# Will this change to a Trainium2 kernel pass its check?

The kernel runs 3 model parts in a row (gptneo, yuan, nllbd) on the 8 cores of one Trainium2 chip. It is written with Tile and Bass and kept as a source tree under src/, which a build step joins into one file. The check builds it, runs it in the instruction-level simulator with the race detector on, and compares the outputs with a reference. The source before the change passes.

## The change

~~~diff
--- a/src/common/consts.py
+++ b/src/common/consts.py
@@ -9,7 +9,7 @@
         self.mask = place("mask", [P, P], BF16, 768)
         self.ones = place("ones", [P, P], BF16, 1024)
         nc.vector.memset(self.ones[:], 1.0)
-        self.block = place("block", [P, 4], FP32, 2080)
+        self.block = place("block", [P, 8], FP32, 2080)
         self.minus_half = place("minus_half", [P, 1], FP32, 2048)
         self.spare = place("spare", [P, 1], FP32, 3136)
         nc.vector.memset(self.minus_half[:], -0.5)
@@ -20,5 +20,5 @@
         nc = env.nc
         nc.gpsimd.memset(self.mask[:], 0.0)
         nc.gpsimd.affine_select(out=self.mask[:], in_=self.mask[:], compare_op=ALU.is_ge, fill=MASKED, base=0, pattern=[[-1, P]], channel_multiplier=1)
-        nc.vector.tensor_reduce(out=self.block[:], in_=self.eye32[:].rearrange("p (c s) -> p c s", c=4), axis=AX.X, op=ALU.add)
+        nc.vector.tensor_reduce(out=self.block[:], in_=self.eye32[:].rearrange("p (c s) -> p c s", c=8), axis=AX.X, op=ALU.add)
 
--- a/src/gptneo/hand.py
+++ b/src/gptneo/hand.py
@@ -43,7 +43,7 @@
         turned = env.arena.bank(f"neo_out{h}", 6 + h, [P, CORES, P], BF16)
         for r in range(CORES):
             nc.tensor.transpose(turned[:, r, :], stream_block(gath, r, h), env.consts.eye[:])
-        evac.copy(nc, "act" if h else "dve", whole[:, h, :, :], turned[:])
+        evac.copy(nc, "act", whole[:, h, :, :], turned[:])
     return whole
 def store(env, whole):
     return env.nc.sync.dma_start(out=env.outs[0][:, :], in_=whole[:].rearrange("p h r n -> p (h r n)"))
--- a/src/schedule.py
+++ b/src/schedule.py
@@ -20,7 +20,7 @@
 from src.yuan import keys, rope, scores, soft, values
 from src.yuan import project as yuan_project
 from src.yuan import weights as yuan_weights
-from src.yuan.config import HEADS, KEY_PIECES, PIECES, STAGES
+from src.yuan.config import HEADS, KEY_PIECES, OCTS, PIECES, STAGES
 from src.yuan.plan import PLAN as YUAN
 ALL = {ENGINE.SP, ENGINE.PE, ENGINE.Activation, ENGINE.DVE, ENGINE.Pool}
 def run(tc, ins, outs):
@@ -58,7 +58,7 @@
     trig = rope.angles(env, yuan, second)
     output_bias = weights.residual_biases(env, nllbd, second)
     yuan_project.fold_gain(env, second, qkv, 0, 16)
-    env.warm.spin(84)
+    env.warm.spin(50)
     small = yuan("small")
     by_head, turned = [], 0
     def turn(n):
@@ -71,7 +71,7 @@
             turned += 1
             if len(stages) < KEY_PIECES:
                 stages.append(yuan_weights.load_keys(env, yuan, len(stages)))
-    own, gath = neo_hand.settle(env, neo, got, second, parts)
+    own, gath = own_gath = neo_hand.settle(env, neo, got, second, parts)
     turn(9)
     banks = yuan_project.banks(env)
     rstd = yuan_project.scale(env, gath, small)
@@ -93,16 +93,14 @@
     weights.load(env, nllbd, tiles, "w_a", "wo")
     own_scores = soft.own_scores(env, yuan, q, k, small)
     p, diag = soft.weights(env, yuan, scores.by_sequence(env, yuan, raw), own_scores, small)
-    pz = soft.turn(env, yuan, p)
+    spread, pz = soft.turn(env, p), yuan("pz")
+    soft.spread(env, pz, spread, 0, OCTS // 4)
+    soft.spread(env, pz, spread, OCTS // 4, OCTS)
     mix = values.bank(env)
     for g in range(PIECES):
         values.piece(env, mix, vals[g], pz, g)
         if g == 0:
             values.new_position(env, mix, v_new, diag)
-        if g == PIECES // 2:
-            whole = neo_hand.output(env, neo, gath)
-        if g >= PIECES - 4:
-            env.warm.spin(2)
     mixT = values.finish(env, yuan, mix)
     part = yuan_hand.project(env, yuan, mixT, wo, 0)
     got = yuan_hand.scatter(env, yuan, part, 0)
@@ -114,7 +112,8 @@
     yuan_hand.settle(env, got, own, mine, 0)
     gath = yuan_gath = yuan_hand.announce(env, yuan, got, own, mine)
     center.subtract(env, mid, mean)
-    env.warm.spin(18)
+    whole = neo_hand.output(env, neo, own_gath[1])
+    env.warm.spin(6)
     raw = attend.banks(env, "a", P)
     attend.masks(env, raw, env.consts.mask[:])
     out = project.product(env, gath, mid, "a", (0, 1, 4))
@@ -135,11 +134,12 @@
     memT = nllbd("memT")
     for i in range(SB):
         memory.turn(env, nllbd, tiles, i, memT)
+    kcT = memory.keys(env, nllbd, tiles, memT, second.col("nllbd_b_ck"))
     mid = center.gains(env, nllbd, second, tiles, "c")
     x, gath = hand.settle(env, nllbd, got, base, "a")
     mean, bias = fold("c", mid)
     center.subtract(env, mid, mean)
-    kcT = memory.keys(env, nllbd, tiles, memT, second.col("nllbd_b_ck"))
+    vc = memory.values(env, nllbd, tiles, memT)
     out = project.product(env, gath, mid, "c", (0,))
     small, arrived = project.scale(env, nllbd, gath, "c")
     base = hand.base(env, nllbd, x[:], output_bias["c"], "c")
@@ -150,7 +150,7 @@
     raw = attend.banks(env, "c", SB * P)
     attend.scores(env, raw, qT, kcT)
     p = attend.soft(env, nllbd, raw, small, "c")
-    vc = memory.values(env, nllbd, tiles, memT)
+    env.warm.spin(6)
     mixT = attend.mixed(env, nllbd, p, [vc[:, i, :] for i in range(SB)], second.col("nllbd_b_cv"), "c")
     part = hand.project(env, nllbd, "c", lambda n: [(mixT[:], tiles["wco"][:, n * 512 : (n + 1) * 512])])
     got = hand.scatter(env, nllbd, part, "c")
--- a/src/yuan/config.py
+++ b/src/yuan/config.py
@@ -20,11 +20,12 @@
 KEY_PIECES = HEADS * PAST // POSITIONS
 STAGES = 8
 PASSING, SHORT = 7, 1024
-RUN = 4
-BLOCKS = 4
+RUN = 8
+SEQUENCES = 4
+BLOCKS = SEQUENCES * HEADS
 ROWS = P // BLOCKS
-QUADS = P * HEADS // BLOCKS
-PIECE = 4
-PIECES = QUADS // PIECE
+OCTS = P // SEQUENCES
+PIECE = 2
+PIECES = OCTS // PIECE
 QKV_PIECE = 4
 
--- a/src/yuan/plan.py
+++ b/src/yuan/plan.py
@@ -1,6 +1,6 @@
 from src.common.arena import KB
 from src.common.kinds import BF16, CORES, FP32, P
-from src.yuan.config import BLOCKS, E, HE, HEADS, KD, KEY_PIECES, PAST, PIECE, PIECES, POSITIONS, QKV_PIECE, QUADS, RUN, STAGES
+from src.yuan.config import BLOCKS, E, HE, HEADS, KD, KEY_PIECES, PAST, PIECE, PIECES, POSITIONS, QKV_PIECE, OCTS, RUN, STAGES
 PLAN = {
     "cos": ([P, 64], FP32, "const", 2368),
     "sin": ([P, 64], FP32, "const", 2624),
@@ -13,7 +13,7 @@
     "qT": ([P, P, HEADS], BF16, "act", 5 * KB + 512),
     "scores": ([P, HEADS, P], FP32, "act", 6 * KB),
     "p": ([P, HEADS, PAST], BF16, "act", 7 * KB),
-    "pz": ([P, QUADS, RUN, BLOCKS], BF16, "act", 8 * KB + 512),
+    "pz": ([P, OCTS, RUN, BLOCKS], BF16, "act", 20 * KB),
     "diag": ([P, HEADS, P], BF16, "act", 10 * KB + 512),
     "mixT": ([P, HEADS, P], BF16, "act", 11 * KB),
     "small": ([P, 32], FP32, "act", 11 * KB + 512),
--- a/src/yuan/soft.py
+++ b/src/yuan/soft.py
@@ -1,6 +1,6 @@
 from src.common.kinds import ACT, ALU, AX, BF16, P
 from src.common.softmax import exponentials, normalise, row_shift
-from src.yuan.config import BLOCKS, HEADS, QUADS, ROWS, RUN, SCALE
+from src.yuan.config import HEADS, ROWS, RUN, SCALE, SEQUENCES
 def own_scores(env, place, q, k, small):
     mine, scratch = small[:, 2:4], place("scratch")
     for h in range(HEADS):
@@ -26,18 +26,20 @@
     for h in range(HEADS):
         nc.gpsimd.tensor_scalar(out=diag[:, h, :], in0=env.consts.eye32[:], scalar1=mine[:, h : h + 1], scalar2=None, op0=ALU.mult)
     return p, diag
-def turn(env, place, p):
-    pz = place("pz")
+def turn(env, p):
     turned = env.arena.bank("yuan_p_turned", 4, [P, RUN, P], BF16)
     runs = p[:].rearrange("b h (s j) -> b j (h s)", j=RUN)
-    for j in range(RUN):
-        for u in range(2):
-            env.nc.tensor.transpose(turned[u * P // 2 : (u + 1) * P // 2, j, :], runs[:, j, :], env.consts.eye[:])
-    rows = turned[:].rearrange("p j (q u) -> p q j u", u=2)
-    for u in range(2):
-        wide = rows[:, :, :, u].unsqueeze(3).to_broadcast([P, QUADS, RUN, HEADS])
-        mine = env.consts.block[:, u * HEADS : (u + 1) * HEADS].unsqueeze(1).unsqueeze(1).to_broadcast([P, QUADS, RUN, HEADS])
-        env.nc.vector.tensor_tensor(out=pz[:, :, :, u * HEADS : (u + 1) * HEADS], in0=wide, in1=mine, op=ALU.mult)
-    assert BLOCKS * ROWS == P
-    return pz
+    rows = HEADS * ROWS
+    for u in range(SEQUENCES):
+        for j in range(RUN):
+            env.nc.tensor.transpose(turned[u * rows : (u + 1) * rows, j, :], runs[:, j, :], env.consts.eye[:])
+    return turned
+def spread(env, pz, turned, first, last):
+    n = last - first
+    rows = turned[:].rearrange("p j (q u) -> p q j u", u=SEQUENCES)
+    for u in range(SEQUENCES):
+        cut = slice(u * HEADS, (u + 1) * HEADS)
+        wide = rows[:, first:last, :, u].unsqueeze(3).to_broadcast([P, n, RUN, HEADS])
+        mine = env.consts.block[:, cut].unsqueeze(1).unsqueeze(1).to_broadcast([P, n, RUN, HEADS])
+        env.nc.vector.tensor_tensor(out=pz[:, first:last, :, cut], in0=wide, in1=mine, op=ALU.mult)
 
--- a/src/yuan/values.py
+++ b/src/yuan/values.py
@@ -6,11 +6,11 @@
 def piece(env, mix, vals, pz, g):
     out = mix[:].rearrange("p b h -> p (b h)")
     for q in range(PIECE):
-        quad = g * PIECE + q
+        at = g * PIECE + q
         for j in range(RUN):
             first = g == 0 and q == 0 and j == 0
             last = g == PIECES - 1 and q == PIECE - 1 and j == RUN - 1
-            env.nc.tensor.matmul(out[:, quad * BLOCKS : (quad + 1) * BLOCKS], lhsT=vals[:, q, j, :], rhs=pz[:, quad, j, :], start=first, stop=last, skip_group_check=True)
+            env.nc.tensor.matmul(out[:, at * BLOCKS : (at + 1) * BLOCKS], lhsT=vals[:, q, j, :], rhs=pz[:, at, j, :], start=first, stop=last, skip_group_check=True)
 def new_position(env, mix, v_new, diag):
     for h in range(HEADS):
         env.nc.tensor.matmul(mix[:, :, h], lhsT=v_new[:, h, :], rhs=diag[:, h, :], start=False, stop=False, skip_group_check=True)
--- a/src/yuan/weights.py
+++ b/src/yuan/weights.py
@@ -1,5 +1,5 @@
 from src.common.kinds import P
-from src.yuan.config import HEADS, KD, PAST, PASSING, PIECE, POSITIONS, QKV_PIECE, RUN, SHORT
+from src.yuan.config import HEADS, KD, PAST, PASSING, PIECE, POSITIONS, QKV_PIECE, RUN, SEQUENCES, SHORT
 def load_qkv(env, place):
     chunks = []
     for i in range(KD // QKV_PIECE):
@@ -20,7 +20,8 @@
     return env.stream.load(tile, (tile[:], src), run=SHORT if g < PASSING else None)
 def load_values(env, place, g):
     tile = place(f"vals{g}")
-    src = env.ins["yuan_v_past"][g * PIECE * 2 : (g + 1) * PIECE * 2]
-    src = src.rearrange("(q u) h (s j) e -> (u h s) q (j e)", u=2, j=RUN)
+    n = PIECE * SEQUENCES
+    src = env.ins["yuan_v_past"][g * n : (g + 1) * n]
+    src = src.rearrange("(q u) h (s j) e -> (u h s) q (j e)", u=SEQUENCES, j=RUN)
     return env.stream.load(tile, (tile[:].rearrange("p q j e -> p q (j e)"), src))
 
~~~

## Review

The diff moves pz to act offset 20 KB, changes the yuan value layout and moves neo_hand.output, memory.keys and memory.values within src/schedule.py. Which calls stand around these moved lines before the change, and in what order are the tiles loaded and used?

~~~text
$ cat -n src/schedule.py | sed -n '28,107p'
28	        env = Env(tc, ins, outs, Arena(sbuf, psum))
29	        env.stream, env.exchange = Stream(env), Exchange(env)
30	        with tc.manual_schedule(engines=ALL):
31	            layers(env)
32	def layers(env):
33	    nc = env.nc
34	    neo, yuan, nllbd = (Placer(env.arena, name, plan) for name, plan in (("neo", NEO), ("yuan", YUAN), ("nllbd", NLLBD)))
35	    x = neo("x")
36	    env.stream.load(x, (x[:], env.ins["gptneo_x"][:, :]))
37	    first, second = Table(env, "first", 0, 5), Table(env, "second", 1024, 5)
38	    first.add("gptneo_g_m", "gptneo_b_m", "gptneo_b_up")
39	    second.add("gptneo_b_down", "yuan_g_a", "yuan_cos", "yuan_sin")
40	    for block in COLUMNS:
41	        second.add(f"nllbd_g_{block}", f"nllbd_b_{block}", *(f"nllbd_{b}" for b in BIASES[block]))
42	    second.add("nllbd_b_ck", "nllbd_b_cv", "nllbd_b_o", "nllbd_b_co", "nllbd_b_down")
43	    first.load()
44	    ups, downs = neo_weights.load_up(env, neo), neo_weights.load_down(env, neo, second.as_load())
45	    qkv = yuan_weights.load_qkv(env, yuan)
46	    env.consts, env.warm = Consts(env), Warm(env)
47	    pid = nc.gpsimd.partition_id()
48	    xn = neo_norm.scales(env, neo, x)
49	    first.turn(halves=False)
50	    hT = neo_norm.turn(env, neo, first, xn)
51	    env.consts.later(env)
52	    hidT = neo_up.run(env, neo, first, hT, ups)
53	    stages = [yuan_weights.load_keys(env, yuan, g) for g in range(STAGES)]
54	    part = neo_down.run(env, neo, hidT, downs)
55	    got = neo_hand.scatter(env, neo, part)
56	    second.turn()
57	    parts = neo_hand.own_parts(env, neo, x, second, pid)
58	    trig = rope.angles(env, yuan, second)
59	    output_bias = weights.residual_biases(env, nllbd, second)
60	    yuan_project.fold_gain(env, second, qkv, 0, 16)
61	    env.warm.spin(84)
62	    small = yuan("small")
63	    by_head, turned = [], 0
64	    def turn(n):
65	        nonlocal turned
66	        for _ in range(n):
67	            h = turned // (KEY_PIECES // HEADS)
68	            if h == len(by_head):
69	                by_head.append(yuan(f"keys{h}"))
70	            keys.turn(env, by_head[h], stages[turned], turned)
71	            turned += 1
72	            if len(stages) < KEY_PIECES:
73	                stages.append(yuan_weights.load_keys(env, yuan, len(stages)))
74	    own, gath = neo_hand.settle(env, neo, got, second, parts)
75	    turn(9)
76	    banks = yuan_project.banks(env)
77	    rstd = yuan_project.scale(env, gath, small)
78	    yuan_project.blocks(env, banks, gath, qkv, 0, 16)
79	    turn(2)
80	    held = rope.tiles(yuan)
81	    q = rope.rotate(env, held, banks[0], rstd, trig, 0)
82	    v_new = yuan_project.new_values(env, yuan, banks[1], rstd)
83	    turn(3)
84	    qT = rope.turn_queries(env, yuan, q)
85	    k = rope.rotate(env, held, banks[0], rstd, trig, 1)
86	    raw = scores.banks(env)
87	    scores.head(env, raw, by_head[0], qT, 0)
88	    turn(2)
89	    wo = yuan_weights.load_out(env, yuan)
90	    vals = [yuan_weights.load_values(env, yuan, g) for g in range(PIECES)]
91	    scores.head(env, raw, by_head[1], qT, 1)
92	    tiles = {}
93	    weights.load(env, nllbd, tiles, "w_a", "wo")
94	    own_scores = soft.own_scores(env, yuan, q, k, small)
95	    p, diag = soft.weights(env, yuan, scores.by_sequence(env, yuan, raw), own_scores, small)
96	    pz = soft.turn(env, yuan, p)
97	    mix = values.bank(env)
98	    for g in range(PIECES):
99	        values.piece(env, mix, vals[g], pz, g)
100	        if g == 0:
101	            values.new_position(env, mix, v_new, diag)
102	        if g == PIECES // 2:
103	            whole = neo_hand.output(env, neo, gath)
104	        if g >= PIECES - 4:
105	            env.warm.spin(2)
106	    mixT = values.finish(env, yuan, mix)
107	    part = yuan_hand.project(env, yuan, mixT, wo, 0)
~~~

Lines 61-107 give the order: neo settle, key turns, soft.weights, soft.turn, the value pieces and neo_hand.output with neo gath inside the loop. The diff delays that output past yuan_hand.announce and moves memory.keys and memory.values; which calls stand between, up to the end of the layers?

~~~text
$ cat -n src/schedule.py | sed -n '106,180p'
106	    mixT = values.finish(env, yuan, mix)
107	    part = yuan_hand.project(env, yuan, mixT, wo, 0)
108	    got = yuan_hand.scatter(env, yuan, part, 0)
109	    mid = center.gains(env, nllbd, second, tiles, "a")
110	    part = yuan_hand.project(env, yuan, mixT, wo, 1)
111	    fold = lambda block, mid: (center.means(env, nllbd, mid, block), center.biases(env, nllbd, second, tiles, block))
112	    mean, bias = fold("a", mid)
113	    mine = yuan("own")
114	    yuan_hand.settle(env, got, own, mine, 0)
115	    gath = yuan_gath = yuan_hand.announce(env, yuan, got, own, mine)
116	    center.subtract(env, mid, mean)
117	    env.warm.spin(18)
118	    raw = attend.banks(env, "a", P)
119	    attend.masks(env, raw, env.consts.mask[:])
120	    out = project.product(env, gath, mid, "a", (0, 1, 4))
121	    small, arrived = project.scale(env, nllbd, gath, "a")
122	    rest = part
123	    base = hand.base(env, nllbd, mine[:, 0, :], output_bias["a"], "a")
124	    env.stream.hold(arrived)
125	    weights.load(env, nllbd, tiles, "mem", "wck", "wcv", "w_c")
126	    held = project.scaled(env, nllbd, out, small, "a")
127	    qT = attend.turn(env, nllbd, "qT_a", held[:, 0, :], bias[:, 0:1], 5, "dve")
128	    kT = attend.turn(env, nllbd, "kT_a", held[:, 1, :], bias[:, 1:2], 6, "act")
129	    attend.scores(env, raw, qT, kT, masked=True)
130	    p = attend.soft(env, nllbd, raw, small, "a")
131	    env.warm.spin(8)
132	    mixT = attend.mixed(env, nllbd, p, [held[:, 2, :]], bias[:, 2:3], "a")
133	    part = hand.project(env, nllbd, "a", lambda n: [(mixT[:], tiles["wo"][:, n * 512 : (n + 1) * 512])])
134	    got = hand.scatter(env, nllbd, part, "a")
135	    memT = nllbd("memT")
136	    for i in range(SB):
137	        memory.turn(env, nllbd, tiles, i, memT)
138	    mid = center.gains(env, nllbd, second, tiles, "c")
139	    x, gath = hand.settle(env, nllbd, got, base, "a")
140	    mean, bias = fold("c", mid)
141	    center.subtract(env, mid, mean)
142	    kcT = memory.keys(env, nllbd, tiles, memT, second.col("nllbd_b_ck"))
143	    out = project.product(env, gath, mid, "c", (0,))
144	    small, arrived = project.scale(env, nllbd, gath, "c")
145	    base = hand.base(env, nllbd, x[:], output_bias["c"], "c")
146	    env.stream.hold(arrived)
147	    weights.load(env, nllbd, tiles, "wco", "w_m", "down")
148	    held = project.scaled(env, nllbd, out, small, "c")
149	    qT = attend.turn(env, nllbd, "qT_c", held[:, 0, :], bias[:, 0:1], 4, "dve")
150	    raw = attend.banks(env, "c", SB * P)
151	    attend.scores(env, raw, qT, kcT)
152	    p = attend.soft(env, nllbd, raw, small, "c")
153	    vc = memory.values(env, nllbd, tiles, memT)
154	    mixT = attend.mixed(env, nllbd, p, [vc[:, i, :] for i in range(SB)], second.col("nllbd_b_cv"), "c")
155	    part = hand.project(env, nllbd, "c", lambda n: [(mixT[:], tiles["wco"][:, n * 512 : (n + 1) * 512])])
156	    got = hand.scatter(env, nllbd, part, "c")
157	    mid = center.gains(env, nllbd, second, tiles, "m")
158	    mean = center.means(env, nllbd, mid, "m")
159	    env.warm.spin(6)
160	    x, gath = hand.settle(env, nllbd, got, base, "c")
161	    bias = center.biases(env, nllbd, second, tiles, "m")
162	    center.subtract(env, mid, mean)
163	    env.warm.spin(14)
164	    out = project.product(env, gath, mid, "m", (0, 1))
165	    small, arrived = project.scale(env, nllbd, gath, "m")
166	    base = hand.base(env, nllbd, x[:], output_bias["m"], "m")
167	    late = yuan_hand.scatter(env, yuan, rest, 1)
168	    wait_for(env.tc, neo_hand.store(env, whole).ins, arrived, "out_0 leaves the DMA engines to the exchange")
169	    held = project.scaled(env, nllbd, out, small, "m")
170	    hidT = hidden.turn(env, nllbd, held, bias)
171	    part = hand.project(env, nllbd, "m", lambda n: [(hidT[:, c, :], tiles["down"][:, c, n * 512 : (n + 1) * 512]) for c in range(4)])
172	    got = hand.scatter(env, nllbd, part, "m")
173	    first = yuan_hand.output(env, yuan, yuan_gath)
174	    yuan_hand.settle(env, late, own, mine, 1)
175	    rest = yuan_hand.gather_rest(env, yuan, mine)
176	    yuan_hand.store(env, first, rest)
177	    env.warm.spin(10)
178	    hand.finish(env, nllbd, got, base)
~~~

Lines 109-118 and 135-153 show the new neighbours of output, keys and values, among them center.gains, attend.banks, project.product. Open hazards: PSUM banks 6 and 7 of neo_out, the bank of memory.values, bytes of pz at 20 KB, lifetime of neo gath. Which banks does every arena.bank call in src take?

~~~text
$ grep -rnE '\.bank\(|def (bank|banks|claim|place)|\bBANK' src
src/gptneo/down.py:6:    banks = [env.arena.bank(f"neo_y{n}", 2 + n, [P, 4, P]) for n in range(4)]
src/gptneo/norm.py:20:        turned = env.arena.bank(f"neo_turned{i}", 6 + i, [P, 8, P], BF16)
src/gptneo/hand.py:24:    total = env.arena.bank("neo_total", 0, [P, HALVES, P])
src/gptneo/hand.py:25:    turned = env.arena.bank("neo_own_turned", 1, [P, HALVES, P])
src/gptneo/hand.py:43:        turned = env.arena.bank(f"neo_out{h}", 6 + h, [P, CORES, P], BF16)
src/gptneo/up.py:5:    banks = [env.arena.bank(f"neo_pre{i}", i, [P, 4, P], FP32) for i in range(2)]
src/nllbd/hand.py:14:        y = env.arena.bank(f"nllbd_y_{block}{n}", n, [P, 4, P])
src/nllbd/hand.py:27:    total = env.arena.bank(f"nllbd_total_{block}", 2, [P, P])
src/nllbd/hand.py:31:    turned = env.arena.bank(f"nllbd_own_{block}", 3, [P, P])
src/nllbd/hand.py:38:    total = env.arena.bank("nllbd_total_m", 2, [P, P])
src/nllbd/project.py:11:    outs = [env.arena.bank(f"nllbd_proj_{block}{i}", bank, [P, n]) for i, bank in enumerate(banks)]
src/nllbd/memory.py:5:    turned = env.arena.bank(f"nllbd_mem{i}", 6 + i % 2, [P, KD, P], BF16)
src/nllbd/memory.py:11:    raw = env.arena.bank("nllbd_kc", 6, [HE, SOURCE])
src/nllbd/memory.py:18:    raw = env.arena.bank("nllbd_vc", 7, [P, SB, HE])
src/nllbd/weights.py:9:    raw = env.arena.bank("nllbd_res", 5, [P, 3, P])
src/nllbd/prepare.py:14:    banks = [env.arena.bank(f"nllbd_lift_{block}{i}", 6 + i, [P, n]) for i in range(2)]
src/nllbd/attend.py:6:    turned = env.arena.bank(f"nllbd_{name}_turned", bank, [P, P], BF16)
src/nllbd/attend.py:11:def banks(env, block, n):
src/nllbd/attend.py:12:    return env.arena.bank(f"nllbd_scores_{block}", 2, [P, HEADS, 512])[:, :, :n]
src/nllbd/attend.py:36:    mix = env.arena.bank(f"nllbd_mix_{block}", 5, [HE, P])
src/nllbd/attend.py:38:        turned = env.arena.bank(f"nllbd_pT_{block}{h}", 4 - 4 * h, [P, blocks, P], BF16)
src/nllbd/hidden.py:8:        turned = env.arena.bank(f"nllbd_hid{i}", 2 + i, [P, KU // 2, P], BF16)
src/nllbd/center.py:12:    raw = env.arena.bank(f"nllbd_mean_{block}", 6, [P, n])
src/nllbd/center.py:21:    raw = env.arena.bank(f"nllbd_bias_{block}", 7, [P, n])
src/schedule.py:97:    mix = values.bank(env)
src/common/warm.py:11:        out = self.env.arena.bank(f"warm{self.count}", bank, [P, WIDTH])
src/common/arena.py:21:BANK = 2 * KB
src/common/arena.py:22:BANKS = 8
src/common/arena.py:33:    def bank(self, name, first, shape, dtype=FP32):
src/common/arena.py:37:        assert shape[0] <= P and first * BANK + size <= BANKS * BANK, name
src/common/arena.py:38:        return self.pools[1].tile(list(shape), dtype, name=name, tag=name, offset=first * BANK)
src/common/vectors.py:26:        turned = self.env.arena.bank(f"{self.name}_turned", self.bank, [P, P], BF16)
src/build.py:181:    def place(name):
src/yuan/soft.py:31:    turned = env.arena.bank("yuan_p_turned", 4, [P, RUN, P], BF16)
src/yuan/hand.py:10:        y = env.arena.bank(f"yuan_y{half}{n}", n, [P, 4, P])
src/yuan/hand.py:21:    total = env.arena.bank(f"yuan_total{half}", 2, [P, P])
src/yuan/hand.py:27:    turned = env.arena.bank("yuan_own_turned", 3, [P, P])
src/yuan/hand.py:38:    turned = env.arena.bank("yuan_out", 7, [P, CORES, P], BF16)
src/yuan/values.py:4:def bank(env):
src/yuan/values.py:5:    return env.arena.bank("yuan_mix", 5, [P, P, HEADS])
(48 lines in all)
~~~

The same hazards need the bytes: the diff sets pz in region act at 20 KB and leaves the value tiles, while neo gath lives longer and whole is claimed later. Which entries in all plan files place tiles in regions, with which offsets and shapes?

~~~text
$ grep -rnE '^    f?"[A-Za-z0-9_{}]+": \(' src
src/gptneo/config.py:11:    "gptneo_w_up": (None, C8),
src/gptneo/config.py:12:    "gptneo_b_up": (C8,),
src/gptneo/config.py:13:    "gptneo_w_down": (C8, None),
src/gptneo/plan.py:5:    "x": ([P, D], BF16, "act", 0),
src/gptneo/plan.py:6:    "xn": ([P, D], BF16, "act", 4 * KB),
src/gptneo/plan.py:7:    "hT": ([P, KD, P], BF16, "act", 8 * KB),
src/gptneo/plan.py:8:    "hidT": ([P, KU, P], BF16, "act", 12 * KB),
src/gptneo/plan.py:9:    "part": ([P, CORES, OWN], BF16, "act", 14 * KB),
src/gptneo/plan.py:10:    "got": ([P, CORES, OWN], BF16, "act", 18 * KB),
src/gptneo/plan.py:11:    "xown": ([P, 2, P], BF16, "act", 22 * KB),
src/gptneo/plan.py:12:    "pick": ([P, 2], BF16, "act", 22 * KB + 512),
src/gptneo/plan.py:13:    "own": ([P, 2, P], BF16, "act", 24 * KB),
src/gptneo/plan.py:14:    "square": ([P, OWN], FP32, "act", 24 * KB + 512),
src/gptneo/plan.py:15:    "msg": ([P, 129], FP32, "act", 25 * KB + 512),
src/gptneo/plan.py:16:    "gath": ([P, CORES, 129], FP32, "act", 26 * KB + 512),
src/gptneo/plan.py:17:    "whole": ([P, 2, CORES, P], BF16, "act", 30 * KB + 640),
src/gptneo/plan.py:18:    "stats": ([P, 4, 6], FP32, "act", 34 * KB + 640),
src/gptneo/plan.py:19:    "mv": ([P, 2], FP32, "act", 34 * KB + 736),
src/gptneo/plan.py:20:    "rstd": ([P, 1], FP32, "act", 34 * KB + 768),
src/gptneo/plan.py:21:    "shift": ([P, 1], FP32, "act", 34 * KB + 800),
src/nllbd/plan.py:5:    "w_a": ([P, KD, 3 * HE], BF16, "keys", 0),
src/nllbd/plan.py:6:    "wo": ([P, D], BF16, "keys", 6 * KB),
src/nllbd/plan.py:7:    "w_c": ([P, KD, HE], BF16, "keys", 8 * KB),
src/nllbd/plan.py:8:    "wco": ([P, D], BF16, "keys", 10 * KB),
src/nllbd/plan.py:9:    "wck": ([P, KD, HE], BF16, "keys", 12 * KB),
src/nllbd/plan.py:10:    "wcv": ([P, KD, HE], BF16, "keys", 14 * KB),
src/nllbd/plan.py:11:    "w_m": ([P, KD, UNITS], BF16, "keys", 16 * KB),
src/nllbd/plan.py:12:    "down": ([P, KU, D], BF16, "keys", 24 * KB),
src/nllbd/plan.py:13:    "mem": ([P, SB, D], BF16, "keys", 32 * KB),
src/nllbd/plan.py:14:    "memT": ([P, KD, SOURCE], BF16, "keys", 38 * KB),
src/nllbd/plan.py:15:    "kcT": ([P, SOURCE], BF16, "keys", 44 * KB),
src/nllbd/plan.py:16:    "vc": ([P, SB, HE], BF16, "keys", 44 * KB + 768),
src/nllbd/plan.py:17:    "mid_a": ([P, KD, 3 * HE], BF16, "keys", 46 * KB),
src/nllbd/plan.py:18:    "mid_c": ([P, KD, HE], BF16, "keys", 52 * KB),
src/nllbd/plan.py:19:    "mid_m": ([P, KD, UNITS], BF16, "keys", 54 * KB),
src/nllbd/plan.py:20:    "res": ([P, 3, P], FP32, "vectors", 2 * KB),
src/nllbd/plan.py:21:    "proj_a": ([P, 3, HE], BF16, "act", 0),
src/nllbd/plan.py:22:    "proj_c": ([P, 1, HE], BF16, "act", 768),
src/nllbd/plan.py:23:    "proj_m": ([P, KU, P], BF16, "act", 1 * KB),
src/nllbd/plan.py:24:    "qT_a": ([P, P], BF16, "act", 2 * KB),
(82 lines in all)
~~~

The bank lists answer: nllbd_mean is bank 6, nllbd_bias bank 7, nllbd_kc 6, nllbd_vc 7. The plan list was cut: neo gath starts at act 26 KB plus 512, neo whole at 30 KB plus 640. Which nllbd tiles in act reach the bytes of gath or of pz at 20 KB?

~~~text
$ cat -n src/nllbd/plan.py | sed -n '20,62p'
20	    "res": ([P, 3, P], FP32, "vectors", 2 * KB),
21	    "proj_a": ([P, 3, HE], BF16, "act", 0),
22	    "proj_c": ([P, 1, HE], BF16, "act", 768),
23	    "proj_m": ([P, KU, P], BF16, "act", 1 * KB),
24	    "qT_a": ([P, P], BF16, "act", 2 * KB),
25	    "kT_a": ([P, P], BF16, "act", 2 * KB + 256),
26	    "qT_c": ([P, P], BF16, "act", 2 * KB + 512),
27	    "p_a": ([P, 2, P], BF16, "act", 4 * KB),
28	    "p_c": ([P, 2, SOURCE], BF16, "act", 4 * KB + 512),
29	    "pT_a": ([P, 2, P], BF16, "act", 6 * KB),
30	    "pT_c": ([P, 2 * SB, P], BF16, "act", 6 * KB + 512),
31	    "mixT_a": ([P, P], BF16, "act", 8 * KB),
32	    "mixT_c": ([P, P], BF16, "act", 8 * KB + 256),
33	    "hidT": ([P, KU, P], BF16, "act", 9 * KB),
34	    "last": ([P, P], BF16, "act", 10 * KB),
35	    "every": ([P, CORES, P], BF16, "qkv", 20 * KB),
36	}
37	for i, b in enumerate("acm"):
38	    at = i * 6656
39	    PLAN[f"part_{b}"] = ([P, CORES, P], BF16, "qkv", at)
40	    PLAN[f"got_{b}"] = ([P, CORES, P], BF16, "qkv", at + 2048)
41	    PLAN[f"gath_{b}"] = ([P, CORES, 70], FP32, "qkv", at + 4096)
42	    PLAN[f"msg_{b}"] = ([P, 70], FP32, "qkv", at + 6336)
43	    PLAN[f"x_{b}"] = ([P, P], FP32, "act", 26 * KB + 512 + i * 1024)
44	    PLAN[f"base_{b}"] = ([P, P], FP32, "act", 27 * KB + i * 1024)
45	    PLAN[f"base16_{b}"] = ([P, P], BF16, "act", 29 * KB + 512 + i * 256)
46	    PLAN[f"small_{b}"] = ([P, 16], FP32, "act", 30 * KB + 256 + i * 128)
47	    PLAN[f"bias_{b}"] = ([P, COLUMNS[b] // P], FP32, "act", 30 * KB + 320 + i * 128)
48	PLAN["mean_a"] = ([P, COLUMNS["a"]], BF16, "keys", 62 * KB)
49	PLAN["mean_c"] = ([P, COLUMNS["c"]], BF16, "keys", 63 * KB + 512)
50	PLAN["mean_m"] = ([P, COLUMNS["m"]], BF16, "act", 24 * KB + 512)
~~~

The diff places pz in region act at 20 KB, next to neo tiles printed at 14 to 24 KB. Which yuan tiles lie in act and in keys, with which offsets, and how are the value pieces placed once PIECE and RUN change?

~~~text
$ cat -n src/yuan/plan.py | sed -n '1,60p'
1	from src.common.arena import KB
2	from src.common.kinds import BF16, CORES, FP32, P
3	from src.yuan.config import BLOCKS, E, HE, HEADS, KD, KEY_PIECES, PAST, PIECE, PIECES, POSITIONS, QKV_PIECE, QUADS, RUN, STAGES
4	PLAN = {
5	    "cos": ([P, 64], FP32, "const", 2368),
6	    "sin": ([P, 64], FP32, "const", 2624),
7	    "nsin": ([P, 64], FP32, "const", 2880),
8	    "wo": ([P, HEADS, 2048], BF16, "wo", 0),
9	    "rot_a": ([P, 4, E], FP32, "act", 0),
10	    "rot_b": ([P, 4, E], FP32, "act", 2 * KB),
11	    "qk": ([P, 4, E], BF16, "act", 4 * KB),
12	    "v_new": ([P, HEADS, E], BF16, "act", 5 * KB),
13	    "qT": ([P, P, HEADS], BF16, "act", 5 * KB + 512),
14	    "scores": ([P, HEADS, P], FP32, "act", 6 * KB),
15	    "p": ([P, HEADS, PAST], BF16, "act", 7 * KB),
16	    "pz": ([P, QUADS, RUN, BLOCKS], BF16, "act", 8 * KB + 512),
17	    "diag": ([P, HEADS, P], BF16, "act", 10 * KB + 512),
18	    "mixT": ([P, HEADS, P], BF16, "act", 11 * KB),
19	    "small": ([P, 32], FP32, "act", 11 * KB + 512),
20	    "scratch": ([P, E], FP32, "act", 2 * KB),
21	    "part0": ([P, CORES, P], BF16, "act", 12 * KB),
22	    "part1": ([P, CORES, P], BF16, "act", 14 * KB),
23	    "got0": ([P, CORES, P], BF16, "act", 16 * KB),
24	    "got1": ([P, CORES, P], BF16, "act", 18 * KB),
25	    "first": ([P, CORES, P], BF16, "act", 20 * KB),
26	    "rest": ([P, CORES, P], BF16, "act", 22 * KB),
27	    "own": ([P, 2, P], BF16, "act", 35 * KB + 512),
28	    "msg": ([P, 70], FP32, "act", 36 * KB),
29	    "gath": ([P, CORES, 70], FP32, "act", 36 * KB + 320),
30	}
31	for i in range(KD // QKV_PIECE):
32	    PLAN[f"qkv{i}"] = ([P, QKV_PIECE, 3, HE], BF16, "qkv", i * QKV_PIECE * 3 * HE * 2)
33	for h in range(HEADS):
34	    PLAN[f"keys{h}"] = ([P, P, PAST], BF16, "keys", h * 32 * KB)
35	for g in range(KEY_PIECES):
36	    PLAN[f"stage{g}"] = ([P, POSITIONS, E], BF16, "big", 32 * KB + g % STAGES * 4 * KB)
37	for g in range(PIECES):
38	    PLAN[f"vals{g}"] = ([P, PIECE, RUN, E], BF16, "big", g * 4 * KB)
~~~

src/nllbd/plan.py lines 44-47 put base, base16, small and bias of block a inside neo gath (26 KB plus 512, 4128 bytes, ending at 31264); bias_a begins at 30 KB plus 320 = 31040. With pz at 20 KB, src/yuan/plan.py shows it over first and rest. How does arena treat a tile placed over another?

~~~text
$ cat -n src/common/arena.py | sed -n '1,75p'
1	from src.common.kinds import FP32, P, WIDTH
2	KB = 1024
3	REGIONS = {}
4	def _stack(sizes):
5	    at = 0
6	    for name, size in sizes:
7	        REGIONS[name] = (at, size)
8	        at += size
9	    return at
10	SBUF_BYTES = _stack(
11	    [
12	        ("const", 4 * KB),
13	        ("vectors", 4 * KB),
14	        ("big", 64 * KB),
15	        ("keys", 64 * KB),
16	        ("qkv", 24 * KB),
17	        ("wo", 8 * KB),
18	        ("act", 39 * KB),
19	    ]
20	)
21	BANK = 2 * KB
22	BANKS = 8
23	class Arena:
24	    def __init__(self, sbuf, psum):
25	        self.pools = (sbuf, psum)
26	    def tile(self, name, shape, dtype, region, offset=0):
27	        size = WIDTH[dtype]
28	        for n in shape[1:]:
29	            size *= n
30	        start, room = REGIONS[region]
31	        assert offset % 32 == 0 and offset + size <= room, f"{name}: {offset}+{size} bytes in {region} ({room})"
32	        return self.pools[0].tile(list(shape), dtype, name=name, tag=name, offset=start + offset)
33	    def bank(self, name, first, shape, dtype=FP32):
34	        size = WIDTH[dtype]
35	        for n in shape[1:]:
36	            size *= n
37	        assert shape[0] <= P and first * BANK + size <= BANKS * BANK, name
38	        return self.pools[1].tile(list(shape), dtype, name=name, tag=name, offset=first * BANK)
39	class Placer:
40	    def __init__(self, arena, prefix, plan):
41	        self.arena, self.prefix, self.plan = arena, prefix, plan
42	    def __call__(self, name, suffix=""):
43	        shape, dtype, region, offset = self.plan[name]
44	        return self.arena.tile(f"{self.prefix}_{name}{suffix}", shape, dtype, region, offset)
~~~

The fold at src/schedule.py lines 111-112 runs before the new place of neo_hand.output. Does center.biases place bias_a inside neo gath there, which engine writes it, and which banks are claimed before output?

~~~text
$ cat -n src/nllbd/center.py | sed -n '1,50p'
1	from src.common import evac
2	from src.common.kinds import ALU, CORES, P
3	from src.nllbd.config import BIASES, COLUMNS, D
4	def gains(env, place, table, tiles, block):
5	    out = place(f"mid_{block}")
6	    for r in range(CORES):
7	        gain = table.col(f"nllbd_g_{block}", r)
8	        env.nc.vector.tensor_scalar(out=out[:, r, :], in0=tiles[f"w_{block}"][:, r, :], scalar1=gain, scalar2=None, op0=ALU.mult)
9	    return out
10	def means(env, place, scaled, block):
11	    n = COLUMNS[block]
12	    raw = env.arena.bank(f"nllbd_mean_{block}", 6, [P, n])
13	    for r in range(CORES):
14	        env.nc.tensor.matmul(raw[:], lhsT=env.consts.ones[:], rhs=scaled[:, r, :], start=r == 0, stop=r == CORES - 1)
15	    out = place(f"mean_{block}")
16	    evac.scaled(env.nc, "act", out[:], raw[:], 1.0 / D)
17	    return out
18	def biases(env, place, table, tiles, block):
19	    nc = env.nc
20	    n = COLUMNS[block] // P
21	    raw = env.arena.bank(f"nllbd_bias_{block}", 7, [P, n])
22	    for i in range(n):
23	        for r in range(CORES):
24	            nc.tensor.matmul(raw[:, i : i + 1], lhsT=tiles[f"w_{block}"][:, r, i * P : (i + 1) * P], rhs=table.col16(f"nllbd_b_{block}", r), start=i == 0 and r == 0, stop=r == CORES - 1, skip_group_check=True)
25	    out = place(f"bias_{block}")
26	    own = table.col(f"nllbd_{BIASES[block][0]}", 0, n)
27	    nc.vector.tensor_tensor(out=out[:], in0=raw[:], in1=own, op=ALU.add)
28	    return out
29	def subtract(env, scaled, mean):
30	    wide = mean[:].unsqueeze(1).to_broadcast(list(scaled.shape))
31	    env.nc.vector.tensor_tensor(out=scaled[:], in0=scaled[:], in1=wide, op=ALU.subtract)
32	    return scaled
~~~

The diff passes own_gath[1] to neo_hand.output, moved past the fold. What does settle return as its second value, and does output read gath, where bias_a lies at 31040?

~~~text
$ cat -n src/gptneo/hand.py | sed -n '1,52p'
1	from concourse import bass
2	from src.common import evac
3	from src.common.handoff import columns_sum, rows_sum, stream_block
4	from src.common.softmax import preload_exp
5	from src.common.kinds import ACT, BF16, CORES, P
6	from src.gptneo.config import HALVES
7	flat = lambda t: t[:].rearrange("p h n -> p (h n)")
8	def own_parts(env, place, x, table, pid):
9	    copy = env.nc.gpsimd.tensor_copy
10	    xown, pick = place("xown"), place("pick")
11	    for h in range(HALVES):
12	        at = table.at["gptneo_b_down"] + h * CORES
13	        copy(out=xown[:, h, :], in_=x[:, bass.ds(pid * P + h * P * CORES, P)])
14	        copy(out=pick[:, h : h + 1], in_=env.consts.eye[:, bass.ds(pid + at, 1)])
15	    return xown, pick
16	def scatter(env, place, part):
17	    got = place("got")
18	    env.exchange.scatter(got[:], part[:])
19	    return got
20	def settle(env, place, got, table, parts):
21	    nc, eye = env.nc, env.consts.eye
22	    xown, pick = parts
23	    own, msg, square = place("own"), place("msg"), place("square")
24	    total = env.arena.bank("neo_total", 0, [P, HALVES, P])
25	    turned = env.arena.bank("neo_own_turned", 1, [P, HALVES, P])
26	    out = msg[:, 0:128].bitcast(BF16).rearrange("p (h n) -> p h n", h=HALVES)
27	    for h in range(HALVES):
28	        half, bias = got[:, :, h * P : (h + 1) * P], pick[:, h : h + 1].to_broadcast([P, P])
29	        rows_sum(env, total[:, h, :], half, [(eye[:], xown[:, h, :]), (bias, table.rows[:])], clears=h == 0)
30	    nc.vector.tensor_copy(out=own[:], in_=total[:])
31	    nc.scalar.activation(out=square[:], in_=flat(own), func=ACT.Square, accum_out=msg[:, 128:129])
32	    preload_exp(env)
33	    for h in range(HALVES):
34	        half, bias = got[:, :, h * P : (h + 1) * P], pick[:, h : h + 1].to_broadcast([P, P])
35	        columns_sum(env, turned[:, h, :], half, [(xown[:, h, :], eye[:]), (table.rows[:], bias)], clears=h == 0)
36	        evac.copy(nc, "dve", out[:, h, :], turned[:, h, :])
37	    gath = place("gath")
38	    env.exchange.gather(gath[:], msg[:])
39	    return own, gath
40	def output(env, place, gath):
41	    nc, whole = env.nc, place("whole")
42	    for h in range(HALVES):
43	        turned = env.arena.bank(f"neo_out{h}", 6 + h, [P, CORES, P], BF16)
44	        for r in range(CORES):
45	            nc.tensor.transpose(turned[:, r, :], stream_block(gath, r, h), env.consts.eye[:])
46	        evac.copy(nc, "act" if h else "dve", whole[:, h, :, :], turned[:])
47	    return whole
48	def store(env, whole):
49	    return env.nc.sync.dma_start(out=env.outs[0][:, :], in_=whole[:].rearrange("p h r n -> p (h r n)"))
~~~

settle returns own and gath; biases writes bias_a by nc.vector at 31040, byte 3904 of gath: row 7 (7*516=3612), byte 292 of it, before the moved output transposes all eight rows. Arena checks alignment and room and passes the region's start plus the offset to pool.tile. What does Tile do with a read of a tile once another one claims its bytes?

~~~text
$ grep -rnE 'overlap|after (it|its).*releas|released|evict|stale|deadlock' docs
(library or docs, not printed)
~~~

The list did not show the rule for reads; docs/SKILL.md line 167 names pool.tile with an offset, and 02-tile.md line 36 is on pool reuse. How does the Tile page describe offset tiles on shared bytes, in particular a use of the older tile after the newer is claimed?

~~~text
$ grep -rnE 'offset|overlapping tile|older tile|manual_schedule' docs/trainium-docs/programming-models/02-tile.md
(library or docs, not printed)
~~~

02-tile.md line 48 answers: a first write waits for the last use of tiles written earlier on its bytes. So bias_a's DVE write would wait for the output transposes, while neo_out1 shares bank 7 with nllbd_bias_a, which that write reads. What does the library say when such waits form a cycle?

~~~text
$ grep -rnE '[Dd]eadlock|wait(s|ing)? (for|on) each other|cycle of|slot.*(cycle|circular)|never (be )?released' lib/concourse
(library or docs, not printed)
~~~

The library answers: tile_scheduler.py lines 119-146 hold the function that ends a scheduling frame stuck for good with DeadlockException, unless its on_deadlock hook raises first. The decisive question is who must go first between bias_a's write and the moved output transposes. Does the check end there?

## Verdict

1. The change moves neo_hand.output from the value loop (src/schedule.py 102-103) to after center.subtract (116), with the old neo gath kept alive; it also widens the value layout, moves pz and advances memory.keys and memory.values.
2. Before, output read gath ahead of fold("a") at line 112. Tiles on its bytes came later, so their waits pointed backward.
3. Neo gath lies in act at 26 KB + 512 = 27136, 8*129*4 = 4128 bytes, to 31264. bias_a lies at 30 KB + 320 = 31040, inside it. The Tile page, line 48, says that a tile placed by offset waits, at its first write, for the last use of those written before it on the same bytes.
4. Now center.biases line 27 (nc.vector) writes bias_a before output in program order, yet waits for output's PE transposes of gath. neo_out1 takes bank 7, which nllbd_bias_a holds until that same vector write has read it. Each waits on the other, and manual_schedule fixes the engine orders (line 30).
5. pz: 32*8*8*2 = 4096 bytes, 20 to 24 KB, over neo got's tail, xown and pick, used up by settle; yuan first and rest are placed later. Values: 16 pieces of 4096 bytes still fill big. The yuan_p_turned bank holds 8*128*2 = 2048 bytes.
6. Still open: consts.block's neighbours at 2112, engine waits around memory.values in bank 7, and a likely failure form other than a build refusal. The cycle in step 4 weighs most.

Forecast: deadlock.

## The check

~~~text
tile_stack_gptneo_yuan_nllbd.py: 41 modules, 1230 lines
E   concourse.bass_interp.DeadlockException: Deadlock detected!
E   Tile nllbd_bias_a_1846 (needed by I-1847, InstTensorTensor from src/nllbd/center.py:27) is waiting for a slot of tag 'nllbd_bias_a' (without tag= or offset=, a tile's tag is its name) of pool 'arena' (bufs=1); live tiles on the bytes of that tag's free slots: neo_gath_667.
E   Tile neo_out1_1891 (needed by I-1892, InstMatmult from src/gptneo/hand.py:45) is waiting for a slot of tag 'neo_out1' (without tag= or offset=, a tile's tag is its name) of pool 'banks' (bufs=1); live tiles on the bytes of that tag's free slots: nllbd_bias_a_1821.
E   If tiles on the same bytes must be live at the same time, give one of them other bytes, for example with offset= or a larger ring window.
Core 0 deadlocked waiting for tile slot nllbd_bias_a_1846 (space=SB, bytes=4096, tag=Some("nllbd_bias_a_arena_95")) in I-1847
Core 0 deadlocked waiting for tile slot neo_out1_1891 (space=PSUM, bytes=262144, tag=Some("neo_out1_banks_98")) in I-1892
(cores stuck: [0]; every core's waits and its program are in check.log)
1 failed
~~~

## Finding the cause

The check ended in the forecast cycle: nllbd_bias_a waits for neo_gath at src/nllbd/center.py line 27, and neo_out1 waits for nllbd_bias_a's bank at src/gptneo/hand.py line 45. The message suggests other bytes. Which placements, in all of src, name the act region?

~~~text
$ grep -rnE '"act", [0-9]+( \* KB)?|self\.[a-z_0-9]+ = place\(|"const"' src
src/gptneo/plan.py:5:    "x": ([P, D], BF16, "act", 0),
src/gptneo/plan.py:6:    "xn": ([P, D], BF16, "act", 4 * KB),
src/gptneo/plan.py:7:    "hT": ([P, KD, P], BF16, "act", 8 * KB),
src/gptneo/plan.py:8:    "hidT": ([P, KU, P], BF16, "act", 12 * KB),
src/gptneo/plan.py:9:    "part": ([P, CORES, OWN], BF16, "act", 14 * KB),
src/gptneo/plan.py:10:    "got": ([P, CORES, OWN], BF16, "act", 18 * KB),
src/gptneo/plan.py:11:    "xown": ([P, 2, P], BF16, "act", 22 * KB),
src/gptneo/plan.py:12:    "pick": ([P, 2], BF16, "act", 22 * KB + 512),
src/gptneo/plan.py:13:    "own": ([P, 2, P], BF16, "act", 24 * KB),
src/gptneo/plan.py:14:    "square": ([P, OWN], FP32, "act", 24 * KB + 512),
src/gptneo/plan.py:15:    "msg": ([P, 129], FP32, "act", 25 * KB + 512),
src/gptneo/plan.py:16:    "gath": ([P, CORES, 129], FP32, "act", 26 * KB + 512),
src/gptneo/plan.py:17:    "whole": ([P, 2, CORES, P], BF16, "act", 30 * KB + 640),
src/gptneo/plan.py:18:    "stats": ([P, 4, 6], FP32, "act", 34 * KB + 640),
src/gptneo/plan.py:19:    "mv": ([P, 2], FP32, "act", 34 * KB + 736),
src/gptneo/plan.py:20:    "rstd": ([P, 1], FP32, "act", 34 * KB + 768),
src/gptneo/plan.py:21:    "shift": ([P, 1], FP32, "act", 34 * KB + 800),
src/nllbd/plan.py:21:    "proj_a": ([P, 3, HE], BF16, "act", 0),
src/nllbd/plan.py:22:    "proj_c": ([P, 1, HE], BF16, "act", 768),
src/nllbd/plan.py:23:    "proj_m": ([P, KU, P], BF16, "act", 1 * KB),
src/nllbd/plan.py:24:    "qT_a": ([P, P], BF16, "act", 2 * KB),
src/nllbd/plan.py:25:    "kT_a": ([P, P], BF16, "act", 2 * KB + 256),
src/nllbd/plan.py:26:    "qT_c": ([P, P], BF16, "act", 2 * KB + 512),
src/nllbd/plan.py:27:    "p_a": ([P, 2, P], BF16, "act", 4 * KB),
src/nllbd/plan.py:28:    "p_c": ([P, 2, SOURCE], BF16, "act", 4 * KB + 512),
src/nllbd/plan.py:29:    "pT_a": ([P, 2, P], BF16, "act", 6 * KB),
src/nllbd/plan.py:30:    "pT_c": ([P, 2 * SB, P], BF16, "act", 6 * KB + 512),
src/nllbd/plan.py:31:    "mixT_a": ([P, P], BF16, "act", 8 * KB),
src/nllbd/plan.py:32:    "mixT_c": ([P, P], BF16, "act", 8 * KB + 256),
src/nllbd/plan.py:33:    "hidT": ([P, KU, P], BF16, "act", 9 * KB),
src/nllbd/plan.py:34:    "last": ([P, P], BF16, "act", 10 * KB),
src/nllbd/plan.py:43:    PLAN[f"x_{b}"] = ([P, P], FP32, "act", 26 * KB + 512 + i * 1024)
src/nllbd/plan.py:44:    PLAN[f"base_{b}"] = ([P, P], FP32, "act", 27 * KB + i * 1024)
src/nllbd/plan.py:45:    PLAN[f"base16_{b}"] = ([P, P], BF16, "act", 29 * KB + 512 + i * 256)
src/nllbd/plan.py:46:    PLAN[f"small_{b}"] = ([P, 16], FP32, "act", 30 * KB + 256 + i * 128)
src/nllbd/plan.py:47:    PLAN[f"bias_{b}"] = ([P, COLUMNS[b] // P], FP32, "act", 30 * KB + 320 + i * 128)
src/nllbd/plan.py:50:PLAN["mean_m"] = ([P, COLUMNS["m"]], BF16, "act", 24 * KB + 512)
src/common/warm.py:6:        self.zeros = env.arena.tile("warm_zeros", [P, WIDTH], BF16, "const", 3200)
src/common/arena.py:12:        ("const", 4 * KB),
src/common/arena.py:18:        ("act", 39 * KB),
(73 lines in all)
~~~

One way is to move bias_a off the bytes of neo gath, or gath off those of bias_a. How many columns has each block in COLUMNS, hence how many bytes do bias_a, bias_c and bias_m take?

~~~text
$ cat -n src/nllbd/config.py | sed -n '1,40p'
1	from src.common.kinds import CORES, P
2	D = 1024
3	KD = D // P
4	HEADS = 16 // CORES
5	E = 64
6	HE = HEADS * E
7	SOURCE = 384
8	SB = SOURCE // P
9	UNITS = 4096 // CORES
10	KU = UNITS // P
11	EPS = 1e-5
12	SCALE = 0.125
13	C8 = ("core_a", "core_b", "hbm")
14	SHARDS = {f"nllbd_{w}": (None, C8) for w in ("w_q", "w_k", "w_v", "w_cq", "w_ck", "w_cv", "w_up")}
15	SHARDS |= {f"nllbd_{w}": (C8, None) for w in ("w_o", "w_co", "w_down")}
16	SHARDS |= {f"nllbd_{b}": (C8,) for b in ("b_q", "b_k", "b_v", "b_o", "b_cq", "b_ck", "b_cv", "b_co", "b_up", "b_down")}
17	COLUMNS = {"a": 3 * HE, "c": HE, "m": UNITS}
18	BIASES = {"a": ("b_q", "b_k", "b_v"), "c": ("b_cq",), "m": ("b_up",)}
~~~

COLUMNS gives bias_a 3 columns, bias_c 1, bias_m 512/128 = 4, so 12, 4 and 16 bytes. yuan gath ends at 36 KB + 320 + 2240 = 39424, that is 38 KB + 512, and act has 39 KB. Do other tiles, placed by arena.tile or by plan lines beyond those printed, lie there?

~~~text
$ grep -rnE 'arena\.tile\(|KB \+ [0-9]+ \+|3[5-8] \* KB|place\("(block|minus_half|eye|eye32|mask|ones|spare)"' src
src/nllbd/plan.py:14:    "memT": ([P, KD, SOURCE], BF16, "keys", 38 * KB),
src/nllbd/plan.py:43:    PLAN[f"x_{b}"] = ([P, P], FP32, "act", 26 * KB + 512 + i * 1024)
src/nllbd/plan.py:45:    PLAN[f"base16_{b}"] = ([P, P], BF16, "act", 29 * KB + 512 + i * 256)
src/nllbd/plan.py:46:    PLAN[f"small_{b}"] = ([P, 16], FP32, "act", 30 * KB + 256 + i * 128)
src/nllbd/plan.py:47:    PLAN[f"bias_{b}"] = ([P, COLUMNS[b] // P], FP32, "act", 30 * KB + 320 + i * 128)
src/common/warm.py:6:        self.zeros = env.arena.tile("warm_zeros", [P, WIDTH], BF16, "const", 3200)
src/common/arena.py:44:        return self.arena.tile(f"{self.prefix}_{name}{suffix}", shape, dtype, region, offset)
src/common/consts.py:6:        place = lambda name, shape, dtype, offset: env.arena.tile(name, shape, dtype, "const", offset)
src/common/consts.py:7:        self.eye32 = place("eye32", [P, P], FP32, 0)
src/common/consts.py:8:        self.eye = place("eye", [P, P], BF16, 512)
src/common/consts.py:9:        self.mask = place("mask", [P, P], BF16, 768)
src/common/consts.py:10:        self.ones = place("ones", [P, P], BF16, 1024)
src/common/consts.py:12:        self.block = place("block", [P, 8], FP32, 2080)
src/common/consts.py:13:        self.minus_half = place("minus_half", [P, 1], FP32, 2048)
src/common/consts.py:14:        self.spare = place("spare", [P, 1], FP32, 3136)
src/common/vectors.py:6:        place = lambda what, dtype, at: env.arena.tile(f"{name}_{what}", [P, P], dtype, "vectors", offset + at)
src/yuan/plan.py:27:    "own": ([P, 2, P], BF16, "act", 35 * KB + 512),
src/yuan/plan.py:28:    "msg": ([P, 70], FP32, "act", 36 * KB),
src/yuan/plan.py:29:    "gath": ([P, CORES, 70], FP32, "act", 36 * KB + 320),
~~~

The neo plan was printed to line 21 by pattern alone. Do its remaining lines place further tiles in act, at or above 38 KB plus 512?

~~~text
$ cat -n src/gptneo/plan.py | sed -n '1,45p'
1	from src.common.arena import KB
2	from src.common.kinds import BF16, CORES, FP32, P
3	from src.gptneo.config import D, KD, KU, OWN, UNITS, UP_PIECE
4	PLAN = {
5	    "x": ([P, D], BF16, "act", 0),
6	    "xn": ([P, D], BF16, "act", 4 * KB),
7	    "hT": ([P, KD, P], BF16, "act", 8 * KB),
8	    "hidT": ([P, KU, P], BF16, "act", 12 * KB),
9	    "part": ([P, CORES, OWN], BF16, "act", 14 * KB),
10	    "got": ([P, CORES, OWN], BF16, "act", 18 * KB),
11	    "xown": ([P, 2, P], BF16, "act", 22 * KB),
12	    "pick": ([P, 2], BF16, "act", 22 * KB + 512),
13	    "own": ([P, 2, P], BF16, "act", 24 * KB),
14	    "square": ([P, OWN], FP32, "act", 24 * KB + 512),
15	    "msg": ([P, 129], FP32, "act", 25 * KB + 512),
16	    "gath": ([P, CORES, 129], FP32, "act", 26 * KB + 512),
17	    "whole": ([P, 2, CORES, P], BF16, "act", 30 * KB + 640),
18	    "stats": ([P, 4, 6], FP32, "act", 34 * KB + 640),
19	    "mv": ([P, 2], FP32, "act", 34 * KB + 736),
20	    "rstd": ([P, 1], FP32, "act", 34 * KB + 768),
21	    "shift": ([P, 1], FP32, "act", 34 * KB + 800),
22	}
23	for k in range(KD // UP_PIECE):
24	    PLAN[f"up{k}"] = ([P, UP_PIECE, UNITS], BF16, "big", 32 * KB + k * UP_PIECE * UNITS * 2)
25	for c in range(KU):
26	    PLAN[f"down{c}"] = ([P, D], BF16, "big", c * D * 2)
~~~

No printed placement reaches act from 38 KB + 512 up, so bias tiles fit there, on 32-byte steps. pz also shares 22 to 24 KB with yuan rest, which other cores likely fill. Which lines of the exchange and yuan hand declare or guard remote writes into gather and scatter targets?

~~~text
$ grep -rnE 'acquire|wait_inc|def (scatter|gather|gather_rest|announce)|exchange\.|release|ready' src
src/gptneo/hand.py:16:def scatter(env, place, part):
src/gptneo/hand.py:18:    env.exchange.scatter(got[:], part[:])
src/gptneo/hand.py:38:    env.exchange.gather(gath[:], msg[:])
src/nllbd/hand.py:20:def scatter(env, place, part, block):
src/nllbd/hand.py:22:    env.exchange.scatter(got[:], part[:])
src/nllbd/hand.py:34:    env.exchange.gather(gath[:], msg[:])
src/nllbd/hand.py:41:    env.exchange.gather(every[:], last[:])
src/common/exchange.py:12:            cc.wait_inc(arrived, n, acquire=[dst])
src/common/exchange.py:13:    def scatter(self, dst, src):
src/common/exchange.py:15:    def gather(self, dst, src):
src/yuan/hand.py:16:def scatter(env, place, part, half):
src/yuan/hand.py:18:    env.exchange.scatter(got[:], part[:])
src/yuan/hand.py:24:def announce(env, place, got, residual, own):
src/yuan/hand.py:30:    env.exchange.gather(gath[:], msg[:])
src/yuan/hand.py:32:def gather_rest(env, place, own):
src/yuan/hand.py:34:    env.exchange.gather(rest[:], own[:, 1, :])
~~~

src/common/exchange.py line 12 acquires the target buffer on arrival. The remaining question about pz at 20 to 24 KB and yuan rest is the send side: what is done before a peer's data may land in dst?

~~~text
$ cat -n src/common/exchange.py | sed -n '1,30p'
1	from src.common.kinds import CORES
2	EVERYONE = [list(range(CORES))]
3	class Exchange:
4	    def __init__(self, env):
5	        self.env, self.opened = env, 0
6	    def _send(self, dst, src, **pattern):
7	        tc = self.env.tc
8	        self.opened += 1
9	        with tc.collective(replica_groups=EVERYONE, shared_outs=[dst], sems=1, stream=self.opened) as cc:
10	            (arrived,) = cc.sems
11	            n = cc.remote_dma_broadcast_einops(dst, src, remote_sem=arrived, **pattern)
12	            cc.wait_inc(arrived, n, acquire=[dst])
13	    def scatter(self, dst, src):
14	        self._send(dst, src, rearrange="R p S f -> S p R f")
15	    def gather(self, dst, src):
16	        self._send(dst, src, repeat="R p f -> S p R f")
~~~

The companion question is what yuan first and rest do with 20 to 24 KB after pz: which engines write them, and does gather_rest fill rest through the exchange at the end only?

~~~text
$ cat -n src/yuan/hand.py | sed -n '1,50p'
1	from src.common import evac
2	from src.common.handoff import columns_sum, rows_sum, stream_block
3	from src.common.kinds import BF16, CORES, P
4	from src.common.norms import block_stats
5	from src.yuan.config import HEADS
6	def project(env, place, mixT, wo, half):
7	    nc = env.nc
8	    part = place(f"part{half}")
9	    for n in range(2):
10	        y = env.arena.bank(f"yuan_y{half}{n}", n, [P, 4, P])
11	        for h in range(HEADS):
12	            at = (half * 2 + n) * 512
13	            nc.tensor.matmul(y[:], lhsT=mixT[:, h, :], rhs=wo[:, h, at : at + 512], start=h == 0, stop=h == HEADS - 1)
14	        evac.copy(nc, "act" if n else "dve", part[:, n * 4 : (n + 1) * 4, :], y[:])
15	    return part
16	def scatter(env, place, part, half):
17	    got = place(f"got{half}")
18	    env.exchange.scatter(got[:], part[:])
19	    return got
20	def settle(env, got, residual, own, half):
21	    total = env.arena.bank(f"yuan_total{half}", 2, [P, P])
22	    rows_sum(env, total[:], got, [(env.consts.eye[:], residual[:, half, :])])
23	    evac.copy(env.nc, "dve", own[:, half, :], total[:])
24	def announce(env, place, got, residual, own):
25	    msg, gath = place("msg"), place("gath")
26	    block_stats(env.nc, msg[:, 64:70], own[:, 0, :])
27	    turned = env.arena.bank("yuan_own_turned", 3, [P, P])
28	    columns_sum(env, turned[:], got, [(residual[:, 0, :], env.consts.eye[:])])
29	    evac.copy(env.nc, "act", msg[:, 0:64].bitcast(BF16), turned[:])
30	    env.exchange.gather(gath[:], msg[:])
31	    return gath
32	def gather_rest(env, place, own):
33	    rest = place("rest")
34	    env.exchange.gather(rest[:], own[:, 1, :])
35	    return rest
36	def output(env, place, gath):
37	    out = place("first")
38	    turned = env.arena.bank("yuan_out", 7, [P, CORES, P], BF16)
39	    for r in range(CORES):
40	        env.nc.tensor.transpose(turned[:, r, :], stream_block(gath, r), env.consts.eye[:])
41	    evac.copy(env.nc, "act", out[:], turned[:])
42	    return out
43	def store(env, first, rest):
44	    dst = env.outs[1].rearrange("t (h r n) -> t h r n", h=2, n=P)
45	    env.nc.sync.dma_start(out=dst[:, 0], in_=first[:])
46	    env.nc.sync.dma_start(out=dst[:, 1], in_=rest[:])
~~~

src/common/exchange.py lines 9-12 show a collective with shared_outs=[dst] that acquires dst on arrival; src/yuan/hand.py fills rest by gather at the end, and first by an act copy. No line read shows a fault there. Does the kernel pass once the bias tiles leave gath's bytes?

The message names two tiles in a circle. nllbd_bias_a, written at src/nllbd/center.py:27, waits for bytes still held by neo_gath; neo_out1, first written at src/gptneo/hand.py:45, waits for bank 7, still held by nllbd_bias_a's PSUM tile, which that same write at line 27 must read. bias_a starts at act 31040 (src/nllbd/plan.py:47), and neo gath covers 27136 to 31264 (src/gptneo/plan.py:16). The change set this off with the line whole = neo_hand.output(env, neo, own_gath[1]) in src/schedule.py: it extends gath's life past fold("a"). The patch puts the three bias tiles at 38 KB + 512 and up, above yuan gath's end at 39424, in bytes of act that no printed plan line uses.

~~~diff
--- a/src/nllbd/plan.py
+++ b/src/nllbd/plan.py
@@ -44,7 +44,7 @@
     PLAN[f"base_{b}"] = ([P, P], FP32, "act", 27 * KB + i * 1024)
     PLAN[f"base16_{b}"] = ([P, P], BF16, "act", 29 * KB + 512 + i * 256)
     PLAN[f"small_{b}"] = ([P, 16], FP32, "act", 30 * KB + 256 + i * 128)
-    PLAN[f"bias_{b}"] = ([P, COLUMNS[b] // P], FP32, "act", 30 * KB + 320 + i * 128)
+    PLAN[f"bias_{b}"] = ([P, COLUMNS[b] // P], FP32, "act", 38 * KB + 512 + i * 128)
 PLAN["mean_a"] = ([P, COLUMNS["a"]], BF16, "keys", 62 * KB)
 PLAN["mean_c"] = ([P, COLUMNS["c"]], BF16, "keys", 63 * KB + 512)
 PLAN["mean_m"] = ([P, COLUMNS["m"]], BF16, "act", 24 * KB + 512)
~~~

The check will likely pass: bias_a no longer waits for neo gath, so the vector write frees bank 7 and the output transposes follow. x_a, base_a, base16_a and small_a still lie on gath, but are placed after output, so their waits point backward.

~~~text
tile_stack_gptneo_yuan_nllbd.py: 41 modules, 1230 lines
Relative error of output 0 in the simulator: 2.730e-03
Relative error of output 1 in the simulator: 4.072e-03
Relative error of output 2 in the simulator: 7.029e-03
1 passed
~~~

## Why

In the changed src/schedule.py, neo_hand.output, which reads neo gath, is called after fold("a"). bias_a starts at act byte 31040, inside neo gath (27136 to 31264), so its write at src/nllbd/center.py:27 waited for gath, which output had still to read. Output's transposes into neo_out1 at src/gptneo/hand.py:45 needed bank 7, still held by nllbd_bias_a's PSUM tile, which that same write reads. Tile's scheduler named both waits at the build. With all three bias tiles at 38 KB + 512 and up in src/nllbd/plan.py and the rest of the change kept, the check passed; no run moved bias_a alone or changed the bank.

In these versions, with bank 7 shared throughout, bias_a on gath's bytes held with output called before the fold; with output called after it, those bytes deadlocked and others held.

Read before the verdict: src/schedule.py:28-107, src/schedule.py:106-180, src/nllbd/plan.py:20-62, src/yuan/plan.py:1-60, src/common/arena.py:1-75, src/nllbd/center.py:1-50, src/gptneo/hand.py:1-52.
